# Will this change to a Trainium2 kernel pass its check?

The kernel runs 4 model parts in a row (eva02, gmlpl, whispd, pythia410) on the 8 cores of one Trainium2 chip. It is written with Tile and Bass and kept as a source tree under src/, which a build step joins into one file. The check builds it, runs it in the instruction-level simulator with the race detector on, and compares the outputs with a reference. The source before the change passes.

## The change

~~~diff
--- a/src/pythia410/cache.py
+++ b/src/pythia410/cache.py
@@ -22,8 +22,8 @@
             done.append(s.dve(nc.vector.tensor_copy(dst, ps)))
     s.keep(done, p.kt, *env.arena.homes(banks))
     return done
-def clear(env, p):
-    env.nc.gpsimd.memset(p.qd[:], 0.0)
+def clear(env, s, p):
+    s.keep(s.dve(env.nc.vector.memset(p.qd[:], 0.0)), p.qd)
 def tables(env, p):
     nc, n = env.nc, c.ROT
     both = [c.B, 2, 2, n]
--- a/src/schedule.py
+++ b/src/schedule.py
@@ -115,31 +115,31 @@
         m.gather(w.mix[:], STATS)
     down.rest(env.fill)
     enter = Enter(env, g, k, gb)
-    with meet(env, "a", gb.rows[0][:], w.pays[:]) as m:
+    with meet(env, "a", gb.rows[0][:], w.pays[:], eb.land[:, 2:3, :]) as m:
         norm = OwnNorm(env, gb)
         eva.finish(env, k, e, "b", 2, norm)
         whisp.cross_enter(env, k, w, lambda s: norm.apply(s, eb.out, None))
         m.gather(gb.xn[0][:], SPREAD, a=16)
         whisp.cross_attend(env, k, w)
         m.scatter(w.pay[:], "R (S a) n -> S a R n", a=wc.OWN)
+        m.scatter(eb.part[:, 2:3, :], a=16)
     wload.output_weights(env, w, stream, "co", after=w.mixt)
     pload.keys(env, q, stream, pcache.CHUNKS[3:])
     pload.down(env, q, stream, 1)
     pload.attention_weights(env, q, stream, after=w.pays)
-    with meet(env, "a", w.xn[:], gb.st_all[:], eb.land[:, 2:3, :]) as m:
+    with meet(env, "a", w.xn[:], gb.st_all[:]) as m:
         whisp.join(env, k, w, enter)
         m.gather(w.xn2[:], whisp.TO_ALL)
         m.gather(gb.st_rows[:], STATS)
-        m.scatter(eb.part[:, 2:3, :], a=16)
     pload.up(env, q, stream, after=w.xn)
     pload.values(env, q, stream, 1)
     pload.bias_rows(env, q, stream)
     gmlp.store(env, ga)
     eva.columns(env, k, q.cols)
-    pythia.turn_keys(env, k, q, pcache.CHUNKS[:3], warmers=3)
-    pcache.clear(env, q)
+    pythia.turn_keys(env, k, q, pcache.CHUNKS[:3])
+    eva.finish_rest(env, k, e, 1)
     with meet(env, "a", w.land[:, 0, :], w.y[:]) as m:
-        whisp.feed_forward(env, k, w)
+        whisp.feed_forward(env, k, w, lambda s: pcache.clear(env, s, q))
         m.scatter(w.pd[:], whisp.TO_OWNERS, a=wc.OWN)
         whisp.seed_finish(env, k, w)
         gmlp.norm_gate(env, k, g, "b")
@@ -147,7 +147,6 @@
         whisp.finish(env, k, w)
         m.gather(w.y2own[:], whisp.TO_ALL)
     pload.values(env, q, stream, 0, after=w.y)
-    eva.finish_rest(env, k, e, 1)
     pcache.tables(env, q)
     GmlpPieces(env, g, k, gb).output(env.fill)
     eva.pieces(env, 3)
--- a/src/whispd/steps.py
+++ b/src/whispd/steps.py
@@ -67,10 +67,10 @@
         other.out(s, 5, other.stats(s))
         s.keep(t, p.xn2)
         s.keep(low, a.pairs[0])
-def feed_forward(env, k, p, idle=0):
+def feed_forward(env, k, p, beside):
     with Section(env, "whisp_ffn") as s:
-        warm(env, s, k, idle)
         ready = turn(env, s, p, k, p.xn, p.ht, (4, 6), "g_m", "b_m", None)
+        beside(s)
         warm(env, s, k, 3)
         s.keep(s.now("pe"), p.xn)
         prime(env, s, k, Act.Gelu_apprx_tanh)
~~~

## Review

The diff moves the scatter of eb.part 2:3 into an earlier meet, moves eva.finish_rest ahead of the feed-forward meet, and turns pcache.clear into a keyed vector memset. From the hunks in src/schedule.py, this read is to find which steps surround the moved calls between old and new places.

~~~text
$ cat -n src/schedule.py | sed -n '84,163p'
84	        eva.gate(env, k, e, "b", [1], (0, 2))
85	        eva.gate_last(env, last)
86	        gmlp.ahead(env, k, g)
87	        eva.finish_last(env, last)
88	        m.gather(eb.st_rows[:], STATS)
89	    with meet(env, "a", ga.st_all[:]) as m:
90	        gmlp.project_in(env, k, g, "a", main=False)
91	        m.gather(ga.st_rows[:], STATS)
92	    wenter.residual_rows(env, w)
93	    eva.store(env, ea)
94	    wload.ffn_weights(env, w, stream)
95	    wload.output_weights(env, w, stream, "o", after=ga.st_all)
96	    pload.down(env, q, stream, 0)
97	    gmlp.project_main(env, k, g, "a")
98	    eva.collect_hidden(env, k, e, "b")
99	    down = EvaPieces(env, e, k, eb)
100	    down.down(env.fill)
101	    with meet(env, "a", w.land[:, 0, :], ga.land[:], w.xb[:], env.y1[0:2], eb.land[:, 0:2, :], w.mg[:]) as m:
102	        gmlp.mix(env, k, g, lambda s: normalize(env, s, eb, None))
103	        m.scatter(g.part3[:], whisp.TO_OWNERS, a=wc.OWN)
104	        gmlp.partials(env, k, g)
105	        m.scatter(ga.part[:], a=16)
106	        whisp.enter_rows(env, k, w, g.bout, 1)
107	        m.gather(w.y1[:], whisp.TO_ALL)
108	        eva.pieces(env, 2, (7, 5))
109	        gmlp.finish(env, k, g, "a", ea.out, 1)
110	        m.gather(ga.out[:], TO_DRAM, a=16)
111	        pload.keys(env, q, stream, pcache.CHUNKS[:3], after=w.xb)
112	        whisp.self_norm(env, k, w)
113	        m.scatter(eb.part[:, 0:2, :], a=16)
114	        whisp.self_attend(env, k, w)
115	        m.gather(w.mix[:], STATS)
116	    down.rest(env.fill)
117	    enter = Enter(env, g, k, gb)
118	    with meet(env, "a", gb.rows[0][:], w.pays[:]) as m:
119	        norm = OwnNorm(env, gb)
120	        eva.finish(env, k, e, "b", 2, norm)
121	        whisp.cross_enter(env, k, w, lambda s: norm.apply(s, eb.out, None))
122	        m.gather(gb.xn[0][:], SPREAD, a=16)
123	        whisp.cross_attend(env, k, w)
124	        m.scatter(w.pay[:], "R (S a) n -> S a R n", a=wc.OWN)
125	    wload.output_weights(env, w, stream, "co", after=w.mixt)
126	    pload.keys(env, q, stream, pcache.CHUNKS[3:])
127	    pload.down(env, q, stream, 1)
128	    pload.attention_weights(env, q, stream, after=w.pays)
129	    with meet(env, "a", w.xn[:], gb.st_all[:], eb.land[:, 2:3, :]) as m:
130	        whisp.join(env, k, w, enter)
131	        m.gather(w.xn2[:], whisp.TO_ALL)
132	        m.gather(gb.st_rows[:], STATS)
133	        m.scatter(eb.part[:, 2:3, :], a=16)
134	    pload.up(env, q, stream, after=w.xn)
135	    pload.values(env, q, stream, 1)
136	    pload.bias_rows(env, q, stream)
137	    gmlp.store(env, ga)
138	    eva.columns(env, k, q.cols)
139	    pythia.turn_keys(env, k, q, pcache.CHUNKS[:3], warmers=3)
140	    pcache.clear(env, q)
141	    with meet(env, "a", w.land[:, 0, :], w.y[:]) as m:
142	        whisp.feed_forward(env, k, w)
143	        m.scatter(w.pd[:], whisp.TO_OWNERS, a=wc.OWN)
144	        whisp.seed_finish(env, k, w)
145	        gmlp.norm_gate(env, k, g, "b")
146	        pythia.turn_keys(env, k, q, pcache.CHUNKS[3:], (4, 5), (0, 1, 2))
147	        whisp.finish(env, k, w)
148	        m.gather(w.y2own[:], whisp.TO_ALL)
149	    pload.values(env, q, stream, 0, after=w.y)
150	    eva.finish_rest(env, k, e, 1)
151	    pcache.tables(env, q)
152	    GmlpPieces(env, g, k, gb).output(env.fill)
153	    eva.pieces(env, 3)
154	    with meet(env, "a", gb.land[:], env.y0[2:5], q.land[:, 0, :], env.y1[2:4], q.y[:]) as m:
155	        pythia.tokens(env, k, q, w.y)
156	        eva.pieces(env, len(env.fill.left))
157	        m.scatter(gb.part[:], a=16)
158	        m.gather(eb.out[:], TO_DRAM, a=16)
159	        whisp.store(env, w)
160	        eva.store(env, eb)
161	        pythia.attend(env, k, q, lambda s: own_rows(env, s, g, k, gb, eb.out, 1))
162	        m.scatter(q.part[:], whisp.TO_OWNERS, a=pc.OWN)
163	        m.gather(gb.out[:], TO_DRAM, a=16)
~~~

The first read showed the surrounding order: down.rest at 116, finish at 120, cross_attend at 123, finish_rest at 150. From those lines, this grep asks where finish_rest, eb.land, part, the qd name, meet and turn_keys are defined or used.

~~~text
$ grep -rnE 'finish_rest|def meet|def scatter|def gather|\bqd\b|def turn_keys|\.land\b|def rest|def finish|\bpart\b *=|def feed_forward|feed_forward\(' src
src/gmlpl/output.py:24:    ticks = sum_rows(env, s, k, ps, w.land, w.n, 16, [(k.ones[:, :c.OWN], p.bout), (k.ident[:c.OWN, :c.OWN], x[:c.OWN, :c.D])])
src/gmlpl/output.py:25:    s.keep(ticks[-1], w.land, p.bout, k.picks[16][0], k.ident, k.ones, x)
src/gmlpl/plan.py:37:        self.part = t(f"g_part_{w}", [128, n, c.D])
src/gmlpl/plan.py:44:        self.land = t(f"g_land_{w}", [128, n, c.D])
src/gmlpl/steps.py:60:def finish(env, k, p, wave, x, pair):
src/schedule.py:48:    with meet(env, "a", ea.land[:]) as m:
src/schedule.py:51:    gload.win(env, g, stream, after=ea.land)
src/schedule.py:61:    with meet(env, "b", eb.land[:]) as m:
src/schedule.py:73:    with meet(env, "a", ea.land[:]) as m:
src/schedule.py:101:    with meet(env, "a", w.land[:, 0, :], ga.land[:], w.xb[:], env.y1[0:2], eb.land[:, 0:2, :], w.mg[:]) as m:
src/schedule.py:129:    with meet(env, "a", w.xn[:], gb.st_all[:], eb.land[:, 2:3, :]) as m:
src/schedule.py:141:    with meet(env, "a", w.land[:, 0, :], w.y[:]) as m:
src/schedule.py:142:        whisp.feed_forward(env, k, w)
src/schedule.py:150:    eva.finish_rest(env, k, e, 1)
src/schedule.py:154:    with meet(env, "a", gb.land[:], env.y0[2:5], q.land[:, 0, :], env.y1[2:4], q.y[:]) as m:
src/common/exchange.py:13:    def gather(self, src, pattern, **sizes):
src/common/exchange.py:15:    def scatter(self, src, pattern=SCATTER, **sizes):
src/common/exchange.py:18:def meet(env, stream, *dsts):
src/whispd/plan.py:38:        self.land = t("w_land", [c.T, 1, c.D])
src/whispd/steps.py:70:def feed_forward(env, k, p, idle=0):
src/whispd/steps.py:86:def finish(env, k, p):
src/whispd/steps.py:89:        ticks = add_rows(env, s, k, ps, p.land, 1, c.OWN)
src/whispd/steps.py:90:        s.keep(ticks[-1], p.land, k.picks[c.OWN][0])
src/whispd/enter.py:10:    ticks = sum_rows(env, s, k, ps, p.land, 1, c.OWN, [(k.ones[:, :c.OWN], bias), (k.ident[:c.OWN, :c.OWN], p.x0)])
src/whispd/enter.py:11:    s.keep(ticks[-1], p.land, p.x0, bias, k.picks[c.OWN][0], k.ident, k.ones)
src/pythia410/output.py:39:def finish(env, s, p, k, pair):
src/pythia410/output.py:41:    ticks = sum_rows(env, s, k, ps, p.land, 1, c.OWN, [(ones, p.brow[0]), (ones, p.brow[1]), (k.own[c.OWN][:], p.x)])
src/pythia410/output.py:42:    s.keep(ticks[1], p.land, p.x, *p.brow, k.picks[c.OWN][0], k.own[c.OWN], k.ones)
src/pythia410/plan.py:14:        self.qd = zone.take("p_qd", [128, c.B, 2 * c.B])
src/pythia410/plan.py:44:        self.part = t("p_part", [c.B, c.D])
src/pythia410/plan.py:45:        self.land = t("p_land", [c.B, 1, c.D])
src/pythia410/steps.py:5:def turn_keys(env, k, p, chunks, banks=(4, 6), on_act=(1,), warmers=0):
src/pythia410/steps.py:31:def finish(env, k, p, idle=0):
src/pythia410/attention.py:13:    flat, step = p.qd[:].rearrange("p b n -> p (b n)"), 2 * c.B + 1
src/pythia410/attention.py:22:    s.keep(u, p.qd, p.kt)
src/pythia410/attention.py:29:        mm = nc.tensor.matmul(ps, lhsT=p.qd[:, b, :], rhs=p.kt[:, b, :], start=b == 0, stop=b == c.B - 1)
src/pythia410/attention.py:31:    s.keep(t, p.qd, p.kt)
src/pythia410/cache.py:5:def turn_keys(env, s, p, k, chunks, banks, on_act, free=None):
src/pythia410/cache.py:26:    env.nc.gpsimd.memset(p.qd[:], 0.0)
src/eva02/plan.py:49:        self.land = t(f"e_land_{w}", [128, n, c.D])
(54 lines in all)
~~~

The grep showed meet at src/common/exchange.py:18, eb.land at src/eva02/plan.py:49 and p_qd at src/pythia410/plan.py:14, but its list was cut at 40 of 54, and the definition of finish_rest was not shown. From these lines, this read asks how meet pairs destinations, semaphores and collectives.

~~~text
$ cat -n src/common/exchange.py | sed -n '1,70p'
1	from contextlib import contextmanager
2	from src.common.env import GROUPS
3	SCATTER = "R (S a) b n -> S (R a) b n"
4	SPREAD = "R (b a) n -> S (R a) b n"
5	STATS = "R p f -> S p R f"
6	class Meeting:
7	    def __init__(self, cc, dsts):
8	        self.cc, self.left = cc, list(zip(dsts, cc.sems))
9	    def send(self, src, **word):
10	        dst, sem = self.left.pop(0)
11	        inc = self.cc.remote_dma_broadcast_einops(dst, src, remote_sem=sem, **word)
12	        self.cc.wait_inc(sem, inc, acquire=[dst])
13	    def gather(self, src, pattern, **sizes):
14	        self.send(src, repeat=pattern, sizes=sizes or None)
15	    def scatter(self, src, pattern=SCATTER, **sizes):
16	        self.send(src, rearrange=pattern, sizes=sizes)
17	@contextmanager
18	def meet(env, stream, *dsts):
19	    with env.tc.collective(replica_groups=GROUPS, shared_outs=list(dsts), sems=len(dsts), stream=stream) as cc:
20	        yield Meeting(cc, dsts)
~~~

The same grep placed the eva land tile at src/eva02/plan.py:49. From that line, this read asks where the land and part tiles of wave b are laid in memory.

~~~text
$ cat -n src/eva02/plan.py | sed -n '1,70p'
1	from src.common.arena import F32
2	from src.common.columns import Columns
3	from src.common.norm import NormBuffers, STATS
4	from src.eva02 import config as c
5	class Plan:
6	    def __init__(self, env, k):
7	        a, s = env.arena, env.src
8	        t = a["front"].take
9	        self.x = [t(f"e_x{i}", [128, c.D]) for i in range(c.SLOTS)]
10	        self.xn = [t(f"e_xn{i}", [128, c.D]) for i in range(c.SLOTS)]
11	        self.ht = t("e_ht", [128, c.KT, c.TOKENS])
12	        self.wk, self.wq, self.wv = (t(f"e_w{n}", [128, c.KT, c.COLS]) for n in "kqv")
13	        self.cs = t("e_cs", [128, 2, c.SLOTS, 32])
14	        self.csx = t("e_csx", [128, 2, c.SLOTS, 128])
15	        self.ga16 = t("e_ga16", [128, 2, c.KT])
16	        self.ga = t("e_ga", [128, 2, c.KT], F32)
17	        self.raw = t("e_rawk", [128, c.TOKENS])
18	        self.ln1 = [NormBuffers(a["front"], f"e_ln1_{i}", 128, c.D, k.power) for i in range(c.SLOTS)]
19	        self.turnsin = [t("e_turnsin0", [128, c.TOKENS])]
20	        a["front"].rewind()
21	        self.wgu = t("e_wgu", [128, c.KT, 2, c.FF])
22	        self.wdown = t("e_wdown", [c.FFW, c.FFK, c.D])
23	        t = a["main"].take
24	        self.brow = [None, t("e_brow1", [1, c.D])]
25	        self.bgu = t("e_bgu", [1, 2, c.FF])
26	        self.silu = [t(f"e_silu{i}", [128, c.FF]) for i in range(2)]
27	        vec = [(n, s("eva02_" + n), 128) for n in ("g_m", "b_m")] + [(n, s("eva02_" + n), c.FFW) for n in ("g_hid", "b_hid")]
28	        self.cols2 = Columns(env, a["main"], "e2", 6, vec)
29	        env.main_free = a["main"].at
30	        self.brow[0] = t("e_brow0", [1, c.D])
31	        self.cos = t("e_cos", [128, c.TOKENS])
32	        self.sin = t("e_sin", [128, c.TOKENS])
33	        self.rot = t("e_rot", [128, 128])
34	        self.turnsin.append(t("e_turnsin1", [128, 384]))
35	        self.bq8 = t("e_bq8", [128, 1], F32)
36	        self.kk = t("e_kk", [128, c.TOKENS])
37	        self.v = t("e_v", [128, c.SLOTS, c.COLS])
38	        self.neg = [t(f"e_neg{i}", [128, 1], F32) for i in range(2)]
39	        self.sum = [t(f"e_sum{i}", [128, 1], F32) for i in range(2)]
40	        self.p = [t(f"e_p{i}", [128, c.TOKENS]) for i in range(2)]
41	        self.pt = [t(f"e_pt{i}", [128, c.TOKENS]) for i in range(2)]
42	        self.wo = t("e_wo", [128, c.D])
43	        self.w = {w: Wave(env, a["wave_" + w], k, w) for w in c.WAVES}
44	        self.cols = Columns(env, a["main"], "e", 6, [(n, s("eva02_" + n), 128) for n in ("b_q", "b_k", "b_v")])
45	class Wave:
46	    def __init__(self, env, zone, k, w):
47	        t, n, own = zone.take, len(c.WAVES[w]), c.own_rows(w)
48	        self.name, self.slots, self.own, self.n = w, c.WAVES[w], own, n
49	        self.land = t(f"e_land_{w}", [128, n, c.D])
50	        parts, width = range(c.PARTS[w]), c.D // c.PARTS[w]
51	        self.rows = [t(f"e_rows{i}_{w}", [128, n, width]) for i in parts]
52	        self.ht = t(f"e_ht2_{w}", [128, c.KT, n * 128])
53	        self.part = t(f"e_part_{w}", [128, n, c.D])
54	        self.raw = t(f"e_raw_{w}", [128, n * 128])
55	        self.q = t(f"e_q_{w}", [128, n * 128])
56	        self.mixt = t(f"e_mixt_{w}", [128, n * 128])
57	        self.xo = t(f"e_xo_{w}", [own, c.D])
58	        self.x1 = t(f"e_x1_{w}", [own, c.D], F32)
59	        self.xn = [t(f"e_xn2{i}_{w}", [own, width]) for i in parts]
60	        self.ln = NormBuffers(zone, f"e_ln2_{w}", own, c.D, k.power)
61	        self.hid = t(f"e_hid_{w}", [128, n, c.FF])
62	        self.hst = t(f"e_hst_{w}", [128, n, STATS], F32)
63	        self.st_rows = t(f"e_str_{w}", [n * STATS, 128], F32)
64	        self.st_all = t(f"e_sta_{w}", [n * STATS, 8, 128], F32)
65	        self.mv = t(f"e_mv_{w}", [128, n, 2], F32)
66	        self.hidt = t(f"e_hidt_{w}", [c.FFW, c.FFK, n * 128])
67	        self.out = env.arena["link"].take(f"e_out_{w}", [own, c.D])
~~~

exchange.py lines 8 to 12 pair each send with the next destination and semaphore, so the changed line 118 list matches its send order; eva02/plan.py lines 46 to 67 make e_land_b the first take of Wave, with e_part_b after e_rows and e_ht2. The grep's gmlpl lines at src/gmlpl/plan.py:37 and 44 raise the question: does gb lie over e_land_b, e_part_b or e_hidt_b?

~~~text
$ cat -n src/gmlpl/plan.py | sed -n '1,60p'
1	from concourse import bass
2	from src.common.arena import F32
3	from src.common.columns import Columns
4	from src.common.norm import NormBuffers, STATS
5	from src.gmlpl import config as c
6	class Plan:
7	    def __init__(self, env, k):
8	        a, s = env.arena, env.src
9	        t = a["front"].take
10	        env.gmlp_weights = a["front"].at
11	        self.win = t("g_win", [128, c.KT, 2, c.CH])
12	        self.wout = t("g_wout", [128, c.CK, c.D])
13	        at = a["front"].at
14	        self.wpos = t("g_wpos", [128, c.TILES, c.TOKENS])
15	        env.gmlp_positions = at, a["front"].at
16	        self.wt = t("g_wt", [128, c.TILES, c.TOKENS])
17	        self.gs = t("g_gs", [128, c.CH])
18	        self.bs = t("g_bs", [128, c.CH])
19	        self.v = [t(f"g_v{i}", [128, c.CH]) for i in range(c.TILES)]
20	        t = a["link"].take
21	        self.bv = t("g_bv", [1, c.CH])
22	        self.bpos = t("g_bpos", [1, c.TOKENS])
23	        self.bout = t("g_bout", [1, c.D])
24	        me = env.rank_on(env.nc.sync)
25	        vec = [(n, s("gmlpl_" + n + "0"), 128) for n in ("g_a", "b_a")]
26	        vec += [("b_u", env.ins["gmlpl_b_in0"][bass.ds(me * c.CH, c.CH)], 128)]
27	        self.cols = Columns(env, a["link"], "g", 6, vec)
28	        for w in c.WAVES:
29	            a["wave_" + w].rewind()
30	        self.w = {w: Wave(env, a["wave_" + w], k, w) for w in c.WAVES}
31	        self.part3 = a["wave_a"].take("g_part3", [96, c.D])
32	class Wave:
33	    def __init__(self, env, zone, k, w):
34	        t, n = zone.take, len(c.WAVES[w])
35	        self.name, self.tiles, self.n = w, c.WAVES[w], n
36	        self.tokens = slice(self.tiles[0] * 128, self.tiles[-1] * 128 + 128)
37	        self.part = t(f"g_part_{w}", [128, n, c.D])
38	        parts, width = range(c.PARTS[w]), c.D // c.PARTS[w]
39	        self.xn = [t(f"g_xn{i}_{w}", [c.OWN, width]) for i in parts]
40	        self.out = t(f"g_out_{w}", [c.OWN, c.D])
41	        self.ln = NormBuffers(zone, f"g_ln_{w}", c.OWN, c.D, k.power)
42	        self.rows = [t(f"g_rows{i}_{w}", [128, n, width]) for i in parts]
43	        self.ht = t(f"g_ht_{w}", [128, c.KT, n * 128])
44	        self.land = t(f"g_land_{w}", [128, n, c.D])
45	        self.u = t(f"g_u_{w}", [128, c.CK, n * 128])
46	        self.vst = t(f"g_vst_{w}", [128, n, STATS], F32)
47	        self.st_rows = t(f"g_str_{w}", [n * STATS, 128], F32)
48	        self.st_all = t(f"g_sta_{w}", [n * STATS, 8, 128], F32)
49	        self.mv = t(f"g_mv_{w}", [128, n, 2], F32)
~~~

gmlpl/plan.py lines 29 to 44 rewind the wave zone and lay g_part_b, g_xn0_b, g_out_b, g_rows0_b over the eva tiles, so e_land_b slot 2 may meet g_xn0_b if gmlp's wave b holds fewer tiles than eva's. From WAVES, PARTS and D in those files, what are the sizes?

~~~text
$ grep -rnE '(WAVES|PARTS|^D|, D|OWN|KT|own_rows|SLOTS|TILES)\b.* = |def own_rows|^(D|KT|OWN|WAVES|PARTS|TOKENS|B|T) *=|import.*\bD\b|def finish_rest|finish_rest *=|def finish\(|def take|def rewind' src
src/gmlpl/config.py:2:D = 768
src/gmlpl/config.py:3:KT = D // 128
src/gmlpl/config.py:7:TILES = 4
src/gmlpl/config.py:8:TOKENS = 128 * TILES
src/gmlpl/config.py:10:WAVES = {"a": (0, 1), "b": (2, 3)}
src/gmlpl/config.py:11:OWN = 32
src/gmlpl/config.py:12:PARTS = {"a": 2, "b": 1}
src/gmlpl/output.py:22:def own_rows(env, s, p, k, w, x, pair):
src/gmlpl/steps.py:60:def finish(env, k, p, wave, x, pair):
src/common/arena.py:10:    def take(self, name, shape, dtype=BF16):
src/common/arena.py:20:    def rewind(self, to=None):
src/whispd/config.py:3:D = 768
src/whispd/config.py:4:KT = D // 128
src/whispd/config.py:5:T = 96
src/whispd/config.py:7:OWN = 12
src/whispd/steps.py:86:def finish(env, k, p):
src/whispd/enter.py:8:def own_rows(env, s, p, k, bias, pair):
src/pythia410/config.py:2:D = 1024
src/pythia410/config.py:3:KT = D // 128
src/pythia410/config.py:4:B = 48
src/pythia410/config.py:5:OWN = 6
src/pythia410/output.py:39:def finish(env, s, p, k, pair):
src/pythia410/steps.py:31:def finish(env, k, p, idle=0):
src/eva02/config.py:2:SLOTS = len(ORDER)
src/eva02/config.py:3:TOKENS = 128 * SLOTS
src/eva02/config.py:4:D = 1024
src/eva02/config.py:5:KT = D // 128
src/eva02/config.py:12:PARTS = {"a": 2, "b": 1}
src/eva02/config.py:13:WAVES = {"a": (0, 1), "b": (2, 3, 4)}
src/eva02/config.py:22:def own_rows(wave):
src/eva02/steps.py:64:def own_rows(env, k, p, pipe):
src/eva02/steps.py:139:def finish(env, k, p, wave, pair, norm, idle=0):
src/eva02/steps.py:152:def finish_rest(env, k, p, pair):
src/eva02/attention.py:21:    def take(self):
src/eva02/attention.py:141:    def finish(self):
src/eva02/ffn.py:57:    def finish(self, s):
~~~

The configs give D 1024 with waves b (2, 3, 4) for eva and D 768, waves b (2, 3), OWN 32 for gmlp: at two bytes, e_land_b slot 2 is bytes 4096 to 6144 and g_xn0_b 3072 to 4608, if both start at zero. From src/common/arena.py:10, does take pack tiles plainly, and does anything track overlap?

~~~text
$ cat -n src/common/arena.py | sed -n '1,60p'
1	from concourse import mybir
2	BF16, F32, U8 = mybir.dt.bfloat16, mybir.dt.float32, mybir.dt.uint8
3	WIDTH = {BF16: 2, F32: 4, U8: 1}
4	BASE = 16512
5	TOP = 229312
6	HOME = (0, 0, 1, 1, 2, 2, 3, 4)
7	class Zone:
8	    def __init__(self, nc, name, start, end):
9	        self.nc, self.name, self.start, self.end, self.at, self.high = nc, name, start, end, start, start
10	    def take(self, name, shape, dtype=BF16):
11	        size = WIDTH[dtype]
12	        for n in shape[1:]:
13	            size *= n
14	        size = (size + 31) // 32 * 32
15	        assert self.at + size <= self.end, f"zone {self.name}: {name} needs {size} bytes, {self.end - self.at} left"
16	        tensor = self.nc.alloc_sbuf_tensor_at(name, list(shape), dtype, offset=self.at)
17	        self.at += size
18	        self.high = max(self.high, self.at)
19	        return tensor
20	    def rewind(self, to=None):
21	        self.at = self.start if to is None else to
22	class Arena:
23	    def __init__(self, nc, zones):
24	        self.nc = nc
25	        assert nc.sbuf_base <= BASE
26	        self.slab = nc.alloc_sbuf_tensor("arena", [128, TOP - nc.sbuf_base], U8)
27	        at, self.zones = BASE, {}
28	        for name, size in zones:
29	            self.zones[name] = Zone(nc, name, at, at + size)
30	            at += size
31	        assert at <= TOP, f"zones reach {at - TOP} bytes past the end"
32	        self.pairs = [nc.alloc_psum_tensor(f"banks{i}", [128, 1 + (i < 3), 512], F32) for i in range(5)]
33	    def __getitem__(self, name):
34	        return self.zones[name]
35	    def homes(self, banks):
36	        return [self.pairs[i] for i in sorted({HOME[b] for b in banks})]
37	    def bank(self, i, n=512, rows=128):
38	        return self.pairs[HOME[i]][:rows, i % 2 if i < 6 else 0, :n]
39	    def bank16(self, i, n=1024, rows=128):
40	        return self.pairs[HOME[i]][:].bitcast(BF16)[:rows, i % 2 if i < 6 else 0, :n]
41	    def pair(self, i, n=512, rows=128):
42	        return self.pairs[i][:rows, :, :n]
~~~

Zone.take lays tiles one after another at fixed offsets and has no overlap tracking of its own (arena.py lines 10 to 19), so overlap would have to be handled by Tile or by the schedule. From exchange.py:19, where does the library define the collective, the send and wait_inc, and name shared_outs?

~~~text
$ grep -rnE 'shared_outs|def collective|def remote_dma_broadcast_einops|def wait_inc' lib/concourse
(library or docs, not printed)
~~~

The grep pointed to lib/concourse/tile.py lines 671 to 980 (the collective object, wait_inc, the send) and to kernels/custom_comms/integration.py:7088. From tile.py:692, this read asks when peers may write shared_outs, and whether that covers aliased tensors.

~~~text
$ cat -n lib/concourse/tile.py | sed -n '676,755p'
(library or docs, not printed)
~~~

That read did not settle whether aliased tensors are covered. Still open are who writes g_xn0_b inside the meeting of schedule.py:118 to 124 and whether e_land_b is first in its zone: from OwnNorm at 119, where are its writes?

~~~text
$ grep -rnE 'class OwnNorm|wave_|xn\[|OwnNorm|def apply|eva02.*import|class Enter|gmlpl.*import|Plan\(env|part\[|p_brow|Zone\(|zone\.take' src
src/gmlpl/output.py:3:from src.gmlpl import config as c
src/gmlpl/project.py:3:from src.gmlpl import config as c
src/gmlpl/plan.py:5:from src.gmlpl import config as c
src/gmlpl/plan.py:29:            a["wave_" + w].rewind()
src/gmlpl/plan.py:30:        self.w = {w: Wave(env, a["wave_" + w], k, w) for w in c.WAVES}
src/gmlpl/plan.py:31:        self.part3 = a["wave_a"].take("g_part3", [96, c.D])
src/gmlpl/plan.py:34:        t, n = zone.take, len(c.WAVES[w])
src/gmlpl/steps.py:6:from src.gmlpl import config as c
src/gmlpl/steps.py:7:from src.gmlpl import output, project, spatial
src/gmlpl/steps.py:58:            t = output.partial(env, s, p, w, slice(i * 128, (i + 1) * 128), 128, (2, 0)[i], w.part[:, i, :], [None] * c.CK)
src/gmlpl/enter.py:2:from src.gmlpl import config as c
src/gmlpl/enter.py:3:class OwnNorm:
src/gmlpl/enter.py:11:    def apply(self, s, x, ready):
src/gmlpl/pieces.py:5:from src.gmlpl import config as c
src/gmlpl/pieces.py:6:class Enter:
src/gmlpl/pieces.py:95:        u = s.act(nc.scalar.copy(w.part[:, i, cols], ps))
src/gmlpl/load.py:2:from src.gmlpl import config as c
src/gmlpl/spatial.py:3:from src.gmlpl import config as c
src/main.py:2:from src.eva02.config import SHARDS as EVA
src/main.py:3:from src.gmlpl.config import SHARDS as GMLP
src/schedule.py:8:from src.eva02 import config as ec
src/schedule.py:9:from src.eva02 import load as eload
src/schedule.py:10:from src.eva02 import steps as eva
src/schedule.py:11:from src.eva02.attention import Pipeline
src/schedule.py:12:from src.eva02.ffn import LastSlot, normalize
src/schedule.py:13:from src.eva02.pieces import Pieces as EvaPieces
src/schedule.py:14:from src.eva02.plan import Plan as EvaPlan
src/schedule.py:15:from src.gmlpl import config as gc
src/schedule.py:16:from src.gmlpl import load as gload
src/schedule.py:17:from src.gmlpl import steps as gmlp
src/schedule.py:18:from src.gmlpl.enter import OwnNorm
src/schedule.py:19:from src.gmlpl.output import own_rows
src/schedule.py:20:from src.gmlpl.pieces import Enter, Pieces as GmlpPieces
src/schedule.py:21:from src.gmlpl.plan import Plan as GmlpPlan
src/schedule.py:33:ZONES = (("const", 1792), ("front", 43520), ("main", 22528), ("wave_a", 33920), ("wave_b", 44288), ("side", 58496), ("link", 8192))
src/schedule.py:50:        m.scatter(ea.part[:], a=16)
src/schedule.py:58:            m.gather(part[:], SPREAD, a=16)
src/schedule.py:63:        m.scatter(eb.part[:], a=16)
src/schedule.py:70:        m.gather(eb.xn[0][:], SPREAD, a=16)
src/schedule.py:75:        m.scatter(ea.part[:], a=16)
(101 lines in all)
~~~

The grep placed OwnNorm at src/gmlpl/enter.py:3 with apply at 11; its 40 lines of 101 did not show the first take of wave_b outside the two plans. From src/gmlpl/enter.py, this read asks whether apply writes xn[0] of gb, thus bytes under e_land_b slot 2, and what is kept for that write.

~~~text
$ cat -n src/gmlpl/enter.py | sed -n '1,40p'
1	from src.common.norm import row_apply_parts, row_stats
2	from src.gmlpl import config as c
3	class OwnNorm:
4	    def __init__(self, env, w):
5	        self.env, self.w = env, w
6	    def stats(self, s, sums, ticks, home):
7	        sums = [(sums[0][:c.OWN], ticks[0]), (sums[1][:c.OWN, :c.D - 512], ticks[1])]
8	        self.section, self.ready = s, row_stats(self.env, s, self.w.ln, sums, c.EPS)
9	        s.keep(self.w.ln.read, home)
10	        return self.w.ln.read
11	    def apply(self, s, x, ready):
12	        ready = [self.ready, ready] if s is self.section else None
13	        s.keep(row_apply_parts(self.env, s, self.w.ln, self.w.xn, x[:c.OWN], ready), x)
~~~

enter.py lines 11 to 13 write w.xn for gb through row_apply_parts, so the changed meeting writes bytes under e_land_b slot 2 after its entry. Whether Tile orders, cycles or refuses that is the deciding point: from shared_outs in tile.py, what do the library lines say on overlaps and local access between entry and arrival?

~~~text
$ grep -rnE 'overlap|write block|before the (entry )?barrier|after the (entry )?barrier|shared_outs.*(write|read|race)' lib/concourse/tile.py
(library or docs, not printed)
~~~

The last grep did not settle whether Tile orders or refuses a local write over aliased shared_outs; a refusal or cycle stays unexcluded. On the printed offsets, e_land_b slot 2 and g_xn0_b share bytes 4096 to 4608. Open beside that: the bodies of finish_rest and of the warmers. Does the check report that overlap?

## Verdict

1. The change moves the landing of eb.part slot 2 from the meeting at schedule.py:129 into that at 118, moves finish_rest ahead of feed_forward, drops three warmers and puts clear on the vector engine inside feed_forward.
2. Destinations and sends: exchange.py:10 pairs them in order. The third destination meets the third send, so that count is closed.
3. Memory: both plans lay tiles in wave_b, and gmlpl/plan.py:29 rewinds it. Eva's wave b has three slots of 1024 two-byte values, so e_land_b slot 2 is bytes 4096 to 6144 (eva02/plan.py:49). Gmlp's wave b has two tiles of 768, so g_part_b ends at 2*768*2 = 3072 and g_xn0_b is 3072 to 4608 (plan.py:37 to 39). On 32 partitions, 4096 to 4608 are shared. That e_land_b is the first take in wave_b is likely, not read.
4. Before, norm.apply wrote xn and line 122 sent it in one meeting, and slot 2 was claimed at the entry of the next, at 129.
5. Now slot 2 is claimed at entry at 118, while apply (enter.py:13) writes xn and line 122 reads it after entry. No printed line makes a peer's send wait for this core's write or read of xn. Likely a data race, and it weighs most.
6. Open: finish_rest's inputs and banks, qd's clear against pythia's later use, and whether Tile refuses such aliases. The body of finish_rest was not read.

Forecast: data race.

## The check

~~~text
tile_stack_eva02_gmlpl_whispd_pythia410.py: 50 modules, 2734 lines
E   concourse.bass_interp.WorkerRaceCondition: Worker process crashed during simulation: 1 (exit code 1), 2 (exit code 1), 3 (exit code 1), 4 (exit code 1), 5 (exit code 1), 6 (exit code 1), 7 (exit code 1), 8 (exit code 1)
E   Worker 1 raised bass_rust.RaceCondition: Multi-core race on timed_kernel/e_land_b_192: prior op issued by core 0, current op issued by core 1 (detected on core 0)
E   WRITE(timed_kernel/e_land_b_192) without proper synchronization with prior op READ(timed_kernel/g_xn0_b_246) that updates DMAHOSTGEN1_88 to 128, but this WRITE only waited on DMAHOSTGEN1_88 >= 112. The prior op reads the source of core 0's remote-DMA group 29: 8 of 8 directions arrived; core 0 semaphore 119: arrival value 34, this WRITE is ordered after 32; core 3 semaphore 119: arrival value 34, this WRITE is ordered after 32; core 2 semaphore 119: arrival value 34, this WRITE is ordered after 32; core 5 semaphore 119: arrival value 34, this WRITE is ordered after 32; core 7 semaphore 119: arrival value 34, this WRITE is ordered after 32; core 6 semaphore 119: arrival value 34, this WRITE is ordered after 32; core 4 semaphore 119: arrival value 36, this WRITE is ordered after 32; core 1 semaphore 119: arrival value 34, this WRITE is ordered after 48 (semaphore values counted in increments since the start of the program).
E   Prior Instruction I-2459 :  PL RemoteDMABroadcastHostgenTriggerAnt wait:S[monotonic_255]>=R[Pool_monotonic_255_cnt] out=[dt.bfloat16@timed_kernel/g_rows0_b_250_set:[[1536, 128], [1, 1536]]] in=[dt.bfloat16@timed_kernel/g_xn0_b_246_set:[[768, 32], [1, 768]]] contiguous_bytes=1536 remote_sem=119 remote_sem_name=collective_2_88 local_sem_update=SyncUpdate(sync_type='semaphore', id=128, ant_name='DMAHOSTGEN1_88', update_mode='sem-add-imm', update_value=16, update_reg=None) src_stride_d=0 src_stride_i=4194304 src_stride_j=262144 dst_stride_s=4194304 dst_stride_i=1536 dst_stride_j=262144 dim_i=2 dim_j=16 dst_shared=False cce=0 cce_dtype=0 replica_group_size=8 port_peer_only=False  layer=timed_kernel
E   Current Instruction I-2635 :  PL RemoteDMABroadcastHostgenTriggerAnt wait:S[DMAHOSTGEN1_88]>=128 out=[dt.bfloat16@timed_kernel/e_land_b_192_set+2048:[[3072, 128], [1, 1024]]] in=[dt.bfloat16@timed_kernel/e_part_b_195_set+2048:[[3072, 128], [1, 1024]]] contiguous_bytes=2048 remote_sem=121 remote_sem_name=collective_4_88 local_sem_update=SyncUpdate(sync_type='semaphore', id=130, ant_name='DMAHOSTGEN3_88', update_mode='sem-add-imm', update_value=16, update_reg=None) src_stride_d=4194304 src_stride_i=262144 src_stride_j=0 dst_stride_s=4194304 dst_stride_i=262144 dst_stride_j=0 dim_i=16 dim_j=1 dst_shared=False cce=0 cce_dtype=0 replica_group_size=8 port_peer_only=False  layer=timed_kernel
E   Prior READ AP: PhysicalAccessPattern(ap=[[768, 16], [12288, 2], [1, 768]], offset=0, dtype=dt.bfloat16, dynamic_ap_info=None, memref='timed_kernel/g_xn0_b_246', memsetref='timed_kernel/g_xn0_b_246_set', shape_register=None, bass_ap=None)
E   Current WRITE AP: PhysicalAccessPattern(ap=[[3072, 16], [1, 1024]], offset=51200, dtype=dt.bfloat16, dynamic_ap_info=None, memref='timed_kernel/e_land_b_192', memsetref='timed_kernel/e_land_b_192_set', shape_register=None, bass_ap=None)
E   Shadow view of prior READ:1519
E   Shadow view of current WRITE:1726
E   Prior Instruction Traceback:
E     File "test_sim_stack_eva02_gmlpl_whispd_pythia410.py", line 1161, in test_tile_stack_eva02_gmlpl_whispd_pythia410
E       _rtest()
E     File "test_sim_stack_eva02_gmlpl_whispd_pythia410.py", line 867, in test_tile_stack_eva02_gmlpl_whispd_pythia410
E       _ret = tile_stack_eva02_gmlpl_whispd_pythia410_kernel(tc, ins, outs)
E     File "src/main.py:9, in tile_stack_eva02_gmlpl_whispd_pythia410_kernel
E       schedule__run(tc, ins, outs)
E     File "src/schedule.py:179, in schedule__run
E       schedule__program(env, k, stream, e, g, w, q)
E     File "src/schedule.py:122, in schedule__program
E       m.gather(gb.xn[0][:], common_exchange__SPREAD, a=16)
E     File "src/common/exchange.py:14, in gather
E       self.send(src, repeat=pattern, sizes=sizes or None)
E     File "src/common/exchange.py:11, in send
E       inc = self.cc.remote_dma_broadcast_einops(dst, src, remote_sem=sem, **word)
E     File "concourse/tile.py", line 989, in remote_dma_broadcast_einops
E     File "concourse/bass.py", line 830, in remote_dma_broadcast_einops
E   Current Instruction Traceback:
E     File "test_sim_stack_eva02_gmlpl_whispd_pythia410.py", line 1161, in test_tile_stack_eva02_gmlpl_whispd_pythia410
E       _rtest()
E     File "test_sim_stack_eva02_gmlpl_whispd_pythia410.py", line 867, in test_tile_stack_eva02_gmlpl_whispd_pythia410
E       _ret = tile_stack_eva02_gmlpl_whispd_pythia410_kernel(tc, ins, outs)
E     File "src/main.py:9, in tile_stack_eva02_gmlpl_whispd_pythia410_kernel
E       schedule__run(tc, ins, outs)
E     File "src/schedule.py:179, in schedule__run
E       schedule__program(env, k, stream, e, g, w, q)
E     File "src/schedule.py:125, in schedule__program
E       m.scatter(eb.part[:, 2:3, :], a=16)
E     File "src/common/exchange.py:16, in scatter
...
E       trigger = self.tc.nc.gpsimd.remote_dma_broadcast_einops(
E     File "concourse/bass.py", line 830, in remote_dma_broadcast_einops
E   (The other workers' errors are in this exception's `raised`, and on stderr.)
1 failed
~~~

## Finding the cause

The check answered yes: the detector names a write of e_land_b slot 2 by core 1 against the read of g_xn0_b on core 0. The cure likely lies in the order of takes in gmlpl/plan.py's Wave, which waves a and b share. When are wave a's tiles of eva and gmlp live?

~~~text
$ cat -n src/schedule.py | sed -n '40,92p'
40	    w.cols.clear(env)
41	    eload.first(env, e, stream)
42	    wload.mask(env, w)
43	    eload.second(env, e, stream)
44	    wload.source(env, w, stream)
45	    eva.project(env, k, e, pipe)
46	    Source(env, w, k, env.fill)
47	    eload.third(env, e, stream)
48	    with meet(env, "a", ea.land[:]) as m:
49	        eva.attend(env, pipe, 4, turn_over=True)
50	        m.scatter(ea.part[:], a=16)
51	    gload.win(env, g, stream, after=ea.land)
52	    eva.columns(env, k, e.cols2, w.cols, warmers=5)
53	    k.select(env)
54	    with meet(env, "a", *[r[:] for r in ea.rows]) as m:
55	        eva.attend(env, pipe, 3)
56	        eva.own_rows(env, k, e, pipe)
57	        for part in ea.xn:
58	            m.gather(part[:], SPREAD, a=16)
59	    gload.rows(env, g, stream, after=ea.rows[-1])
60	    wload.attention_weights(env, w, stream)
61	    with meet(env, "b", eb.land[:]) as m:
62	        eva.attend(env, pipe)
63	        m.scatter(eb.part[:], a=16)
64	    with meet(env, "a", ea.st_all[:]) as m:
65	        eva.gate_and_sums(env, k, e, 2)
66	        m.gather(ea.st_rows[:], STATS)
67	    eva.low(env, e, "a")
68	    with meet(env, "b", eb.rows[0][:]) as m:
69	        eva.own_norm(env, k, e, "b", 2)
70	        m.gather(eb.xn[0][:], SPREAD, a=16)
71	    eva.pieces(env, 3, (7, 6, 0))
72	    gload.wout(env, g, stream, after=eb.rows[0])
73	    with meet(env, "a", ea.land[:]) as m:
74	        eva.down(env, k, e, "a")
75	        m.scatter(ea.part[:], a=16)
76	    eva.gate_and_seeds(env, k, e, 1)
77	    with meet(env, "a", *[r[:] for r in ga.rows], env.y0[0:2]) as m:
78	        eva.finish(env, k, e, "a", 1, OwnNorm(env, ga))
79	        for part in ga.xn:
80	            m.gather(part[:], SPREAD, a=16)
81	        m.gather(ea.out[:], TO_DRAM, a=16)
82	    last = LastSlot(env, e, k, eb, 0)
83	    with meet(env, "b", eb.st_all[:]) as m:
84	        eva.gate(env, k, e, "b", [1], (0, 2))
85	        eva.gate_last(env, last)
86	        gmlp.ahead(env, k, g)
87	        eva.finish_last(env, last)
88	        m.gather(eb.st_rows[:], STATS)
89	    with meet(env, "a", ga.st_all[:]) as m:
90	        gmlp.project_in(env, k, g, "a", main=False)
91	        m.gather(ga.st_rows[:], STATS)
92	    wenter.residual_rows(env, w)
~~~

The lines showed wave a's life: ga.rows land in the meeting at 77 while ea.land and ea.part are used from 73 to 78. Which other places rewind or take from wave_b?

~~~text
$ grep -rnE 'wave_b|wave_a|rewind|\.at\b|\.high\b|alloc_sbuf' src
src/gmlpl/plan.py:10:        env.gmlp_weights = a["front"].at
src/gmlpl/plan.py:13:        at = a["front"].at
src/gmlpl/plan.py:15:        env.gmlp_positions = at, a["front"].at
src/gmlpl/plan.py:29:            a["wave_" + w].rewind()
src/gmlpl/plan.py:31:        self.part3 = a["wave_a"].take("g_part3", [96, c.D])
src/schedule.py:33:ZONES = (("const", 1792), ("front", 43520), ("main", 22528), ("wave_a", 33920), ("wave_b", 44288), ("side", 58496), ("link", 8192))
src/schedule.py:176:        env.block_diagonal = env.arena["wave_a"].end - 9216
src/common/arena.py:9:        self.nc, self.name, self.start, self.end, self.at, self.high = nc, name, start, end, start, start
src/common/arena.py:15:        assert self.at + size <= self.end, f"zone {self.name}: {name} needs {size} bytes, {self.end - self.at} left"
src/common/arena.py:16:        tensor = self.nc.alloc_sbuf_tensor_at(name, list(shape), dtype, offset=self.at)
src/common/arena.py:17:        self.at += size
src/common/arena.py:18:        self.high = max(self.high, self.at)
src/common/arena.py:20:    def rewind(self, to=None):
src/common/arena.py:21:        self.at = self.start if to is None else to
src/common/arena.py:26:        self.slab = nc.alloc_sbuf_tensor("arena", [128, TOP - nc.sbuf_base], U8)
src/whispd/plan.py:11:        env.whisp_kept = a["side"].at
src/whispd/plan.py:15:        at = a["side"].at
src/whispd/plan.py:18:        env.whisp_source = at, a["side"].at
src/whispd/plan.py:23:        at = a["side"].at
src/whispd/plan.py:26:        a["side"].rewind(at)
src/whispd/plan.py:29:        at = env.whisp_outputs = a["side"].at
src/whispd/plan.py:32:        end = a["side"].at
src/whispd/plan.py:33:        a["side"].rewind(at)
src/whispd/plan.py:36:        assert a["side"].at == end
src/whispd/plan.py:46:        zone.rewind(env.main_free)
src/whispd/plan.py:48:        at = zone.at
src/whispd/plan.py:50:        zone.rewind(at)
src/whispd/plan.py:52:        after = zone.at
src/whispd/plan.py:53:        zone.rewind(at)
src/whispd/plan.py:56:        zone.rewind(after)
src/whispd/plan.py:58:        at = zone.at
src/whispd/plan.py:60:        env.whisp_y = at, zone.at
src/whispd/plan.py:61:        zone.rewind(at)
src/whispd/plan.py:78:        zone = env.arena["wave_a"]
src/whispd/plan.py:80:        zone.rewind(start)
src/whispd/plan.py:82:        zone.rewind(start)
src/whispd/plan.py:85:        zone.rewind(start)
src/whispd/plan.py:87:        zone.rewind(start)
src/pythia410/plan.py:8:        zone = a["wave_a"]
src/pythia410/plan.py:9:        zone.rewind()
(56 lines in all)
~~~

From eva.finish at src/eva02/steps.py:139 and the moved finish_rest at 152, this read asks which tiles and banks both use.

~~~text
$ cat -n src/eva02/steps.py | sed -n '100,175p'
100	        gate_slots(env, s, k, p, p.w["b"], [0], extra=lambda: own.seed_ffn(env, s, p, k, p.w["a"], pair, True))
101	def gate_last(env, last):
102	    with Section(env, "eva_gate_last") as s:
103	        last.start(s)
104	        env.rank_on(env.nc.vector)
105	def finish_last(env, last):
106	    with Section(env, "eva_gate_out") as s:
107	        last.finish(s)
108	def gate_and_sums(env, k, p, pair):
109	    w = p.w["b"]
110	    with Section(env, "eva_gate_a") as s:
111	        def seeds():
112	            own.seed_attention(env, s, p, k, w, pair)
113	            warm(env, s, k, 4)
114	        gate_slots(env, s, k, p, p.w["a"], range(2), beside=seeds)
115	        s.keep(own.sum_attention(env, s, k, w, pair), env.arena.pairs[pair])
116	def down(env, k, p, wave, slots=None, idle=0):
117	    w, pairs = p.w[wave], env.arena.pairs
118	    slots = range(w.n) if slots is None else slots
119	    with Section(env, f"eva_down_{wave}") as s:
120	        warm(env, s, k, idle)
121	        ready = None
122	        if 0 in slots:
123	            ps_done, mv = shared_stats.collect(env, s, k, w.st_all, w.mv, w.n, 6, c.EPS)
124	            s.keep(ps_done, pairs[3])
125	            env.fill.put(s, 2)
126	            ready = ffn.norm_hidden(env, s, p, k, w, mv, (4, 5, 6), ps_done)
127	            s.keep(s.now("act"), p.cols2.cols)
128	        used = {}
129	        for i in slots:
130	            used[i] = ffn.down_slot(env, s, p, w, i, i % 2, ready, used.get(i - 2))
131	def collect_hidden(env, k, p, wave):
132	    w = p.w[wave]
133	    with Section(env, f"eva_norm_{wave}") as s:
134	        done, mv = shared_stats.collect(env, s, k, w.st_all, w.mv, w.n, 6, c.EPS)
135	        s.keep(done, env.arena.pairs[3])
136	        s.keep(mv, w.mv)
137	        env.fill.put(s, 1)
138	        warm(env, s, k, 2)
139	def finish(env, k, p, wave, pair, norm, idle=0):
140	    w = p.w[wave]
141	    with Section(env, f"eva_out_{wave}") as s:
142	        warm(env, s, k, idle)
143	        if wave == "a":
144	            ps, ticks = own.sum_ffn(env, s, k, w, pair)
145	            done = own.copy_out(env, s, w, ps, norm.stats(s, ps, ticks, env.arena.pairs[pair]), pair)
146	            norm.apply(s, w.out, done)
147	        else:
148	            own.seed_ffn(env, s, p, k, w, pair, False)
149	            ps, ticks = own.sum_ffn(env, s, k, w, pair)
150	            done = own.add_residual(env, s, w, ps, ticks)
151	            norm.stats(s, [w.out[:, ps.cols(h)] for h in range(2)], [done, None], w.out)
152	def finish_rest(env, k, p, pair):
153	    with Section(env, "eva_out_rest") as s:
154	        own.rest(env, s, p, k, p.w["b"], pair)
155	def store(env, w):
156	    for i in w.slots:
157	        t = c.ORDER[i]
158	        env.nc.sync.dma_start(out=env.outs[0][t * 128:(t + 1) * 128, :], in_=env.y0[i])
~~~

steps.py lines 147 to 154 show finish of b summing through pairs and finish_rest calling own.rest; the rewind list was cut at 40 of 56 and had p_ plan lines for wave_a only. From src/pythia410/plan.py:8, does pythia lie in wave_b too, and where do p_qd and the rest sit?

~~~text
$ cat -n src/pythia410/plan.py | sed -n '1,75p'
1	from src.common.arena import F32
2	from src.common.columns import Columns
3	from src.common.norm import NormBuffers
4	from src.pythia410 import config as c
5	class Plan:
6	    def __init__(self, env, k):
7	        a, s = env.arena, env.src
8	        zone = a["wave_a"]
9	        zone.rewind()
10	        self.kt = zone.take("p_kt", [128, c.B, c.KEYS])
11	        self.kc = [zone.take(f"p_kc{i}", [128, c.CHUNK, c.COLS]) for i in range(c.B // c.CHUNK)]
12	        assert zone.at <= env.block_diagonal
13	        zone.rewind(env.block_diagonal)
14	        self.qd = zone.take("p_qd", [128, c.B, 2 * c.B])
15	        a["front"].rewind()
16	        self.vc = [a["front"].take(f"p_vc{i}", [128, n, c.COLS]) for i, n in enumerate(c.SPLIT)]
17	        self.wdown = [None, a["front"].take("p_wdown1", [128, c.FK, c.D // 2])]
18	        assert a["front"].at <= env.gmlp_weights
19	        a["front"].rewind(env.gmlp_positions[0])
20	        self.wdown[0] = a["front"].take("p_wdown0", [128, c.FK, c.D // 2])
21	        assert a["front"].at <= env.gmlp_positions[1]
22	        zone = a["side"]
23	        zone.rewind()
24	        t = zone.take
25	        self.wqkv = t("p_wqkv", [128, c.KT, 3, c.COLS])
26	        self.wo = t("p_wo", [128, c.D])
27	        self.bqkv = t("p_bqkv", [1, 3, c.COLS])
28	        self.cs = t("p_cs", [c.B, 2, c.ROT])
29	        self.tab = t("p_tab", [c.B, 2, 4, c.ROT])
30	        self.ha = t("p_ha", [128, c.KT, c.B])
31	        self.hm = t("p_hm", [128, c.KT, c.B])
32	        vec = [(n, s("pythia410_" + n), 128) for n in ("g_a", "b_a", "g_m", "b_m", "b_up")]
33	        self.cols = Columns(env, zone, "p", 6, vec)
34	        assert zone.at <= env.whisp_kept
35	        zone.rewind(env.whisp_source[0])
36	        self.brow = [t(f"p_brow{i}", [1, c.D]) for i in range(2)]
37	        assert zone.at <= env.whisp_source[1]
38	        zone.rewind(env.whisp_outputs)
39	        self.wup = t("p_wup", [128, c.KT, c.FF])
40	        self.hid = t("p_hid", [128, c.FK, c.B])
41	        zone = a["main"]
42	        zone.rewind(env.main_free)
43	        t = zone.take
44	        self.part = t("p_part", [c.B, c.D])
45	        self.land = t("p_land", [c.B, 1, c.D])
46	        assert zone.at <= env.whisp_y[0]
47	        zone.rewind(env.whisp_y[1])
48	        self.x = t("p_x", [c.B, c.D])
49	        self.xn = t("p_xn", [c.B, c.D])
50	        self.ln = NormBuffers(zone, "p_ln", c.B, c.D, k.power)
51	        self.rt = t("p_rt", [c.B, 4, 4, c.ROT], F32)
52	        self.qkv = t("p_qkv", [c.B, 3, c.COLS])
53	        self.vt = t("p_vt", [128, c.B])
54	        self.neg = t("p_neg", [2 * c.B, 1], F32)
55	        self.sum = t("p_sum", [2 * c.B, 1], F32)
56	        self.p = t("p_p", [2 * c.B, c.KEYS])
57	        self.pt = t("p_pt", [128, 2 * c.B])
58	        self.pn = t("p_pn", [1, 2 * c.B])
59	        self.new = t("p_new", [128, c.B], F32)
60	        self.mixt = t("p_mixt", [128, c.B])
61	        self.yown = t("p_yown", [c.OWN, c.D])
62	        self.y = t("p_y", [c.B, c.D])
~~~

From steps.py:154, this grep asks where own.rest, own.sum_ffn and the reads of w.land lie in src/eva02.

~~~text
$ grep -rnE 'def rest|def sum_ffn|w\.land|def seed_ffn|w\.ht\b|w\.rows|w\.u\b|class NormBuffers|\.take\(' src
src/gmlpl/output.py:11:            mm = nc.tensor.matmul(ps[:, h, :], lhsT=w.u[:, m, tokens], rhs=p.wout[:, m, h * 384:(h + 1) * 384], start=m == 0, stop=m == c.CK - 1)
src/gmlpl/output.py:20:    s.keep(t, w.u, p.wout)
src/gmlpl/output.py:24:    ticks = sum_rows(env, s, k, ps, w.land, w.n, 16, [(k.ones[:, :c.OWN], p.bout), (k.ident[:c.OWN, :c.OWN], x[:c.OWN, :c.D])])
src/gmlpl/output.py:25:    s.keep(ticks[-1], w.land, p.bout, k.picks[16][0], k.ident, k.ones, x)
src/gmlpl/project.py:14:            mm = nc.tensor.matmul(self.env.arena.bank(i, c.CH), lhsT=w.ht[:, kt, i * 128:(i + 1) * 128], rhs=p.win[:, kt, 1, :], start=False, stop=kt == c.KT - 1)
src/gmlpl/project.py:17:                self.s.keep(self.done[i], p.bv, w.ht, p.win)
src/gmlpl/project.py:35:            mm = nc.tensor.matmul(ps, lhsT=p.win[:, kt, 0, m * 128:(m + 1) * 128], rhs=w.ht[:, kt, :], start=kt == 0, stop=kt == c.KT - 1)
src/gmlpl/project.py:38:        used.append(s.act(nc.scalar.activation(out=w.u[:, m, :], in_=ps, func=Act.Gelu_apprx_tanh, bias=p.cols("b_u", m))))
src/gmlpl/project.py:39:    s.keep(t, w.ht, p.win)
src/gmlpl/project.py:40:    s.keep(used[-1], w.u, p.cols.cols)
src/gmlpl/plan.py:31:        self.part3 = a["wave_a"].take("g_part3", [96, c.D])
src/gmlpl/steps.py:22:        ready = turn_slots(env, s, k, w.rows, w.ht, (4, 5, 6), p.cols, "g_a", "b_a", (1, 3, 5), v.block)
src/gmlpl/steps.py:51:        s.keep(mixed, pairs[2], pairs[3], w.u)
src/gmlpl/pieces.py:20:                tr = nc.tensor.transpose(ps[:, j, b * 128:(b + 1) * 128], w.rows[0][:, b, (kt + j) * 128:(kt + j + 1) * 128], self.k.ident[:])
src/gmlpl/pieces.py:25:            u = s.act(nc.scalar.activation(out=w.ht[:, kt + j, :], in_=ps[:, j, :], func=Act.Identity, scale=p.cols("g_a", kt + j), bias=p.cols("b_a", kt + j)))
src/gmlpl/pieces.py:26:        s.keep(t, *w.rows, self.k.ident)
src/gmlpl/pieces.py:27:        s.keep(u, w.ht, p.cols.cols)
src/gmlpl/pieces.py:34:            mm = nc.tensor.matmul(ps, lhsT=w.ht[:, kt, i * 128:(i + 1) * 128], rhs=p.win[:, kt, 1, :], start=False, stop=kt == c.KT - 1)
src/gmlpl/pieces.py:39:        s.keep(t, w.ht, p.win, p.bv, self.k.ones)
src/gmlpl/pieces.py:47:            mm = nc.tensor.matmul(ps, lhsT=p.win[:, kt, 0, m * 128:(m + 1) * 128], rhs=w.ht[:, kt, :], start=kt == 0, stop=kt == c.KT - 1)
src/gmlpl/pieces.py:51:        u = s.act(nc.scalar.activation(out=w.u[:, m, :], in_=ps, func=Act.Gelu_apprx_tanh, bias=p.cols("b_u", m)))
src/gmlpl/pieces.py:52:        s.keep(t, w.ht, p.win)
src/gmlpl/pieces.py:53:        s.keep(u, w.u, p.cols.cols)
src/gmlpl/pieces.py:83:        u = s.dve(nc.vector.tensor_tensor(out=w.u[:, m, :], in0=ps, in1=w.u[:, m, :], op=Alu.mult))
src/gmlpl/pieces.py:85:        s.keep(u, w.u)
src/gmlpl/pieces.py:91:            mm = nc.tensor.matmul(ps, lhsT=w.u[:, m, i * 128:(i + 1) * 128], rhs=p.wout[:, m, cols], start=m == 0, stop=m == c.CK - 1)
src/gmlpl/pieces.py:96:        s.keep(t, w.u, p.wout)
src/gmlpl/spatial.py:51:        mixed.append(s.dve(nc.vector.tensor_tensor(out=w.u[:, m, :], in0=ps, in1=w.u[:, m, :], op=Alu.mult)))
src/schedule.py:101:    with meet(env, "a", w.land[:, 0, :], ga.land[:], w.xb[:], env.y1[0:2], eb.land[:, 0:2, :], w.mg[:]) as m:
src/schedule.py:141:    with meet(env, "a", w.land[:, 0, :], w.y[:]) as m:
src/common/norm.py:10:class NormBuffers:
src/common/norm.py:15:        self.st = zone.take(f"{name}_st", [rows, parts, STATS], F32)
src/common/norm.py:16:        self.mv = zone.take(f"{name}_mv", [rows, 2], F32)
src/common/constants.py:8:        self.ident = zone.take("ident", [128, 128], BF16)
src/common/constants.py:9:        self.ident32 = zone.take("ident32", [128, 128], F32)
src/common/constants.py:10:        self.power = zone.take("power", [128, 1], F32)
src/common/constants.py:11:        self.ones = zone.take("ones_row", [1, 128], BF16)
src/common/constants.py:12:        self.prime = zone.take("prime", [1, 1], F32)
src/common/constants.py:20:            wide = zone.take(f"pick{a}", [8 * a, width], BF16)
src/common/constants.py:27:            self.own[a] = zone.take(f"own{a}", [8 * a, a], BF16)
(65 lines in all)
~~~

p_qd lies in wave_a (pythia410/plan.py:8 to 14), and no printed line puts pythia in wave_b; the last grep was cut at 40 of 65, so own.rest was not shown. In src/eva02, where are rest and sum_ffn, and which tiles are read around land slot 2?

~~~text
$ grep -rnE 'def |w\.(land|part|rows|ht|x1|out|xo)\b' src/eva02/own.py
7:def high(x):
9:def seed_attention(env, s, p, k, w, pair):
10:    t = seed_rows(env, s, Halves(env.arena, pair, w.own, 512), [(k.ones[:, :w.own], p.brow[0]), (k.ident[:w.own, :w.own], w.xo)])
11:    s.keep(t, w.xo, p.brow[0], k.ident, k.ones)
12:def sum_attention(env, s, k, w, pair):
13:    ticks = add_rows(env, s, k, Halves(env.arena, pair, w.own, 512), w.land, w.n, 16)
14:    s.keep(ticks[-1], w.land, k.picks[16][0])
16:def norm_attention(env, s, k, w, pair, ticks, pipe=None):
24:        copied = s.act(nc.scalar.copy(w.x1[:, ps.cols(h)], ps[h]))
29:    done = row_apply_parts(env, s, w.ln, w.xn, w.x1, [t, copied])
31:    s.keep(done, w.x1)
32:def low(env, s, w):
33:    t = s.pool(env.nc.gpsimd.tensor_tensor(out=w.xo[:], in0=w.x1[:], in1=high(w.x1), op=Alu.subtract))
34:    s.keep(t, w.x1, w.xo)
35:def seed_ffn(env, s, p, k, w, pair, whole):
37:    seeds = [(k.ones[:, :32], p.brow[1])] + [(eye, high(w.x1)), (eye, w.xo)] * whole
41:        s.keep(t, w.x1, w.xo, k.ident)
42:def sum_ffn(env, s, k, w, pair):
44:    ticks = add_rows(env, s, k, ps, w.land, 2, 16)
45:    s.keep(ticks[-1], w.land, k.picks[16][0])
47:def add_residual(env, s, w, ps, ticks, rows=slice(0, 32)):
50:        t = s.dve(env.nc.vector.tensor_tensor(out=w.out[rows, ps.cols(h)], in0=ps[h], in1=w.x1[rows, ps.cols(h)], op=Alu.add))
51:    s.keep(t, w.out, w.x1, ps.home)
53:def rest(env, s, p, k, w, pair):
56:    ticks = add_rows(env, s, k, ps, w.land[:, 2:3, :], 1, 16)
57:    s.keep(ticks[-1], w.land, k.picks[16][0], p.brow[1], k.ones)
59:def copy_out(env, s, w, ps, ready, pair):
62:        copied = s.act(env.nc.scalar.copy(w.out[:, ps.cols(h)], ps[h]))
63:    s.keep(copied, w.out, env.arena.pairs[pair])
~~~

own.py lines 44 to 45 sum land slots 0 and 1 in finish but keep the whole w.land, and rest at 56 reads slot 2. finish now runs inside the meeting that owns slot 2, so where are keep and Section?

~~~text
$ grep -rnE 'class Section|def keep|def now|def dve|def pool|def act|held|release|touch|acquire|tile_critical|critical' src/common
src/common/warm.py:19:        self.env, self.first, self.left, self.held = env, [], [], []
src/common/warm.py:33:            self.held.append((bank, body))
src/common/warm.py:38:        for held in [h for h in self.held if bank in (None, h[0])]:
src/common/warm.py:39:            self.held.remove(held)
src/common/warm.py:41:                next(held[1])
src/common/warm.py:43:                s.used[held[0]] = stop.value
src/common/warm.py:44:                s.keep(stop.value, *self.env.arena.homes([held[0]]))
src/common/section.py:11:    def now(self):
src/common/section.py:26:class Section:
src/common/section.py:33:        self.guard = self.env.tc.tile_critical(name=self.name, done=self.done)
src/common/section.py:47:    def act(self, inst):
src/common/section.py:49:    def dve(self, inst):
src/common/section.py:51:    def pool(self, inst):
src/common/section.py:53:    def now(self, name):
src/common/section.py:55:    def keep(self, ticks, *tensors):
src/common/stream.py:11:        with self.env.tc.tile_critical(name="load", done=done):
src/common/exchange.py:12:        self.cc.wait_inc(sem, inc, acquire=[dst])
~~~

The grep did not show the body of keep; it placed Section at src/common/section.py:26 and keep at 55, with tile_critical at 33. Does keep name whole tensors to Tile?

~~~text
$ cat -n src/common/section.py | sed -n '1,75p'
1	from collections import namedtuple
2	Tick = namedtuple("Tick", "line n")
3	class Line:
4	    def __init__(self, tc, name, step=1):
5	        self.sem, self.step, self.n = tc.alloc_semaphore(name), step, 0
6	    def mark(self, inst):
7	        inst.then_inc(self.sem, self.step)
8	        self.n += self.step
9	        return Tick(self, self.n)
10	    @property
11	    def now(self):
12	        return Tick(self, self.n)
13	def flat(ticks):
14	    for t in ticks:
15	        if isinstance(t, (list, tuple)) and not isinstance(t, Tick):
16	            yield from flat(t)
17	        elif t is not None:
18	            yield t
19	def wait(engine, *ticks):
20	    top = {}
21	    for t in flat(ticks):
22	        if t.n > top.get(t.line, 0):
23	            top[t.line] = t.n
24	    for line, n in top.items():
25	        engine.wait_ge(line.sem, n)
26	class Section:
27	    def __init__(self, env, name):
28	        self.env, self.name, self.done = env, name, {}
29	        self.lines, self.kept, self.used, self.primed = env.lines, {}, {}, None
30	    def __enter__(self):
31	        for line in self.lines.values():
32	            line.n = 0
33	        self.guard = self.env.tc.tile_critical(name=self.name, done=self.done)
34	        self.guard.__enter__()
35	        return self
36	    def __exit__(self, *error):
37	        if error[0] is None:
38	            self.env.fill.settle(self)
39	            for (_, line), (ap, n) in self.kept.items():
40	                self.done.setdefault((line.sem, n), []).append(ap)
41	            for line in self.lines.values():
42	                if line.n:
43	                    self.done.setdefault((line.sem, line.n), [])
44	        return self.guard.__exit__(*error)
45	    def pe(self, inst):
46	        return self.lines["pe"].mark(inst)
47	    def act(self, inst):
48	        return self.lines["act"].mark(inst)
49	    def dve(self, inst):
50	        return self.lines["dve"].mark(inst)
51	    def pool(self, inst):
52	        return self.lines["pool"].mark(inst)
53	    def now(self, name):
54	        return self.lines[name].now
55	    def keep(self, ticks, *tensors):
56	        for tick in flat([ticks]):
57	            for tensor in tensors:
58	                key = tensor.name, tick.line
59	                if tick.n > self.kept.get(key, (None, 0))[1]:
60	                    self.kept[key] = tensor[:], tick.n
~~~

section.py lines 33 to 60 show that keep stores tensor[:] with a count, and exit hands both to tile_critical's done; how Tile orders by them was not shown. The race is between bytes of e_land_b slot 2 and g_xn0_b. Does laying g_land_b in wave b straight after g_part_b, with wave a's order left alone, remove it?

The message names core 1's write of e_land_b+2048 elements (the scatter of eb.part slot 2, schedule.py:125) against core 0's read of g_xn0_b, the gather at line 122. Slot 2 is bytes 4096 to 6144 of wave_b; g_xn0_b follows g_part_b at 2*768*2 = 3072 and ends at 4608, so 512 bytes of 32 partitions are shared. Before, slot 2 was claimed by the next meeting, whose entry followed that gather. The change lists eb.land[:, 2:3, :] at 118, so its entry precedes the write and read of xn, and core 1's scatter does not wait for core 0's read. In wave b, putting g_land_b at 3072 to 6144 moves xn to 6144; g_land_b is received in the meeting that lists gb.land, later than finish_rest.

~~~diff
--- a/src/gmlpl/plan.py
+++ b/src/gmlpl/plan.py
@@ -35,13 +35,16 @@
         self.name, self.tiles, self.n = w, c.WAVES[w], n
         self.tokens = slice(self.tiles[0] * 128, self.tiles[-1] * 128 + 128)
         self.part = t(f"g_part_{w}", [128, n, c.D])
+        if w == "b":
+            self.land = t(f"g_land_{w}", [128, n, c.D])
         parts, width = range(c.PARTS[w]), c.D // c.PARTS[w]
         self.xn = [t(f"g_xn{i}_{w}", [c.OWN, width]) for i in parts]
         self.out = t(f"g_out_{w}", [c.OWN, c.D])
         self.ln = NormBuffers(zone, f"g_ln_{w}", c.OWN, c.D, k.power)
         self.rows = [t(f"g_rows{i}_{w}", [128, n, width]) for i in parts]
         self.ht = t(f"g_ht_{w}", [128, c.KT, n * 128])
-        self.land = t(f"g_land_{w}", [128, n, c.D])
+        if w == "a":
+            self.land = t(f"g_land_{w}", [128, n, c.D])
         self.u = t(f"g_u_{w}", [128, c.CK, n * 128])
         self.vst = t(f"g_vst_{w}", [128, n, STATS], F32)
         self.st_rows = t(f"g_str_{w}", [n * STATS, 128], F32)
~~~

The check likely passes: slot 2 then shares bytes with g_land_b, which is received after finish_rest, while g_xn0_b, g_out_b and g_rows0_b move over e_rows0_b and e_ht2_b, likely finished by then. A remaining risk is the moved finish_rest or clear.

~~~text
tile_stack_eva02_gmlpl_whispd_pythia410.py: 50 modules, 2737 lines
Relative error of output 0 in the simulator: 5.331e-03
Relative error of output 1 in the simulator: 6.434e-03
Relative error of output 2 in the simulator: 7.832e-03
Relative error of output 3 in the simulator: 8.294e-03
1 passed
~~~

The fix was run again with one part left out at a time (lines of the changed kernel):
- src/gmlpl/plan.py:38: needed; without it: E   AttributeError: 'gmlpl_plan__Wave' object has no attribute 'land'
- src/gmlpl/plan.py:44: not needed, the check passes without it.

What is left of the fix, which passes:

~~~diff
--- a/src/gmlpl/plan.py
+++ b/src/gmlpl/plan.py
@@ -35,6 +35,8 @@
         self.name, self.tiles, self.n = w, c.WAVES[w], n
         self.tokens = slice(self.tiles[0] * 128, self.tiles[-1] * 128 + 128)
         self.part = t(f"g_part_{w}", [128, n, c.D])
+        if w == "b":
+            self.land = t(f"g_land_{w}", [128, n, c.D])
         parts, width = range(c.PARTS[w]), c.D // c.PARTS[w]
         self.xn = [t(f"g_xn{i}_{w}", [c.OWN, width]) for i in parts]
         self.out = t(f"g_out_{w}", [c.OWN, c.D])
~~~

## Why

With the layout of src/gmlpl/plan.py before the fix, g_xn0_b and slot 2 of e_land_b share bytes 4096 to 4608 of wave_b on 32 partitions. The change put eb.land[:, 2:3, :] among the destinations of the meeting at src/schedule.py:118, which also gathers gb.xn[0]. The race detector reported core 1's scatter into that slot as not properly synchronized with core 0's read of g_xn0_b for the gather. An extra take of 3072 bytes after g_part_b moved g_xn0_b past slot 2, and the check passed with the change kept; that take moved the later gb tiles too, so it is the message that singles out g_xn0_b. Carry away: here slot 2, sharing bytes with g_xn0_b, failed as a destination of the meeting that gathers g_xn0_b, and held when claimed in the next meeting or with the bytes separated.

Read before the verdict: src/schedule.py:84-163, src/common/exchange.py:1-70, src/eva02/plan.py:1-70, src/gmlpl/plan.py:1-60, src/common/arena.py:1-60, lib/concourse/tile.py:676-755, src/gmlpl/enter.py:1-40.
